# Will this change to a Trainium2 kernel pass its check?

The kernel runs 3 model parts in a row (ditl, santa, persimmon) on the 8 cores of one Trainium2 chip. It is written with Tile and Bass and kept as a source tree under src/, which a build step joins into one file. The check builds it, runs it in the instruction-level simulator with the race detector on, and compares the outputs with a reference. The source before the change passes.

## The change

~~~diff
--- a/src/santa/layer.py
+++ b/src/santa/layer.py
@@ -44,25 +44,44 @@
     weights.up(env, (2, 3))
     at = {name: env.pack_b.at[name][0] for name in env.pack_b.at}
     env.b_up, gains = at["b_up"], (at["g_m"], at["b_m"])
-    env.gains = gains
-    env.rest, one = out.Products(env, m, 0, (1, 3, 6, 7)), ln.Second(env, m, 1, c.power3)
-    with tc.collective(replica_groups=ALL, shared_outs=[m.h2s1[:]], sems=1) as cc:
-        out.products(env, env.rest, 3, 1)
+    landing = [getattr(m, f"zo0{n}")[:] for n in range(4)] + [m.h2s1[:], m.h2s0[:], env.y0_all[:, :, :]]
+    with tc.collective(replica_groups=ALL, shared_outs=landing, sems=5) as cc:
+        rest, one, two = out.Products(env, m, 0, (1, 3, 6, 7)), ln.Second(env, m, 1, c.power3), ln.Second(env, m, 0, c.power4)
+        out.products(env, rest, 3, 1)
         out.sums(env, m, 1, 0, x, 0)
-        out.products(env, env.rest, 3, 1)
+        out.products(env, rest, 3, 1)
         with section(env, "b_ln2", 0) as s:
             out.add(env, m, s, 1, 1, x)
             one.spread(s)
             turns = iter((2, 2, 2, 0))
-            one.level(s, lambda: env.rest.run(s, next(turns), dve=False))
+            one.level(s, lambda: rest.run(s, next(turns), dve=False))
             env.nc.tensor.wait_ge(s.dve.sem, s.dve.n)
             one.turn(s, gains)
-        exchange.gather(cc, 0, m.h2s1[:], m.h21[:], "R p k i -> S p R k i")
-    env.stream.behind(m.h21)
-    weights.down(env)
-    persimmon.coefficients(env)
-    persimmon.turn_keys(env, range(12), 0)
-    out.add_bias(env, m, 1, 6)
+        exchange.gather(cc, 2, m.h2s1[:], m.h21[:], "R p k i -> S p R k i")
+        for i in range(4):
+            give(cc, 0, m, 0, i)
+        env.stream.behind(m.h21)
+        weights.down(env)
+        persimmon.coefficients(env)
+        persimmon.turn_keys(env, range(12), 0)
+        out.add_bias(env, m, 1, 6)
+        ffn.up(env, m, 1, 0, env.b_up)
+        env.stream.pause()
+        ffn.up(env, m, 1, 1, env.b_up)
+        env.stream.pause()
+        out.sums(env, m, 0, 0, x, 0)
+        ditl.finish(env, cc, 4)
+        with section(env, "b_ln2b", 1) as s:
+            out.add(env, m, s, 0, 1, x)
+            two.spread(s)
+        ffn.up(env, m, 1, 2, env.b_up, two.level)
+        env.stream.pause()
+        with section(env, "b_ln2c", 1) as s:
+            two.turn(s, gains)
+        exchange.gather(cc, 3, m.h2s0[:], m.h20[:], "R p k i -> S p R k i")
+        ffn.up(env, m, 1, 3, env.b_up)
+        env.stream.pause()
+        out.add_bias(env, m, 0, 4)
 def down(env, cc, slot, g, nb, between=None, then=None):
     m = env.santa
     part = ffn.down(env, m, g, nb, between)
@@ -78,38 +97,19 @@
     with exchange.on_core_0(env):
         env.nc.sync.dma_start(out=env.outs[1][384 * g : 384 * g + 384, cols].rearrange("(r i) f -> r i f", i=48), in_=env.y1[g][nb])
 def block_1(env):
-    tc, m, stream, x, two = env.tc, env.santa, env.stream, env.ditl.y, ln.Second(env, env.santa, 0, env.consts.power4)
-    landing = [getattr(m, f"zo0{n}")[:] for n in range(4)] + [m.h2s0[:], env.y0_all[:, :, :], m.z0[:], m.z1[:]]
+    tc, m, stream = env.tc, env.santa, env.stream
+    landing = [m.z0[:], m.z1[:], m.z2[:], m.z3[:], env.y1[1][0:2]]
     with tc.collective(replica_groups=ALL, shared_outs=landing, sems=6) as cc:
-        for i in range(4):
-            give(cc, 0, m, 0, i)
-        ffn.up(env, m, 1, 0, env.b_up)
-        stream.pause()
-        ffn.up(env, m, 1, 1, env.b_up)
-        stream.pause()
-        ditl.finish(env, cc, 3)
-        ffn.up(env, m, 1, 2, env.b_up)
-        stream.pause()
-        out.sums(env, m, 0, 0, x, 1)
-        ffn.up(env, m, 1, 3, env.b_up, lambda s: (out.add(env, m, s, 0, 1, x), two.spread(s)))
-        stream.pause()
-        with section(env, "b_ln2c", 0) as s:
-            two.level(s)
         ditl.store(env, (0,))
-        send = lambda env: exchange.gather(cc, 2, m.h2s0[:], m.h20[:], "R p k i -> S p R k i")
-        down(env, cc, 4, 1, 0, lambda s, t: two.turn(s, env.gains) if t == 1 else None, send)
-        stream.pause()
-        out.add_bias(env, m, 0, 4)
-        ditl.store(env, (2,))
-        down(env, cc, 5, 1, 1)
-        stream.pause()
-        persimmon.load_projection(env, 0)
-    with tc.collective(replica_groups=ALL, shared_outs=[m.z2[:], m.z3[:], env.y1[1][0:2]], sems=4) as cc:
-        for nb in (2, 3):
-            down(env, cc, nb - 2, 1, nb)
+        for nb in range(4):
+            down(env, cc, nb, 1, nb)
             stream.pause()
-            persimmon.load_projection(env, nb - 1)
-            add_up(env, cc, nb, 1, nb - 2, nb % 2)
+            if nb == 0:
+                ditl.store(env, (2,))
+            else:
+                persimmon.load_projection(env, nb - 1)
+            if nb > 1:
+                add_up(env, cc, 2 + nb, 1, nb - 2, nb % 2)
 def block_0(env):
     tc, m, c, stream = env.tc, env.santa, env.persimmon, env.stream
     with tc.collective(replica_groups=ALL, shared_outs=[c.hs[:], c.xr[:], env.y1[1][2:4], m.z0[:], m.z1[:]], sems=6) as cc:
~~~

## Review

The diff moves four gives, the four ffn.up calls of group 1, the group-0 sums and the second LayerNorm from block_1 into the earlier collective of src/santa/layer.py, and renumbers slots. This look at the file named in the hunk headers asks how give, down, add_up and the collectives stand before the change, and which slots and semaphores they use.

~~~text
$ cat -n src/santa/layer.py | sed -n '1,80p'
1	from src.common import exchange, warm
2	from src.common.section import section
3	from src.common.types import ALL
4	from src.ditl import layer as ditl
5	from src.persimmon import layer as persimmon
6	from src.persimmon import weights as persimmon_weights
7	from src.santa import attention, ffn, fold, ln, out, plan, qkv, weights
8	def load(env):
9	    env.santa = env.arena.table("b", plan.TABLE)
10	    env.pack_b = fold.load(env, env.santa)
11	    out.build(env, env.santa)
12	def early(env):
13	    nc, m = env.nc, env.santa
14	    env.pack_b.turn(nc, env.arena.bank(3), env.consts.ident)
15	    fold.bias(env, m)
16	    weights.out(env)
17	def give(cc, slot, m, g, i):
18	    nb = out.ORDER[i]
19	    zs = [getattr(m, f"zo{g}{n}")[:] for n in out.ORDER[i - 1 : i + 1]] if i % 2 else None
20	    exchange.scatter(cc, slot + i // 2, getattr(m, f"zo{g}{nb}")[:], getattr(m, f"po{g}{nb}")[:], "R (S i) t f -> S (R i) t f", i=16, wait=i % 2 == 1, acquire=zs)
21	def attention_half(env):
22	    tc, m, x, c = env.tc, env.santa, env.ditl.y, env.consts
23	    landing = [m.xs0[:], m.xs1[:], m.kvs[:]] + [getattr(m, f"zo1{n}")[:] for n in range(4)]
24	    with tc.collective(replica_groups=ALL, shared_outs=landing, sems=5) as cc:
25	        warm.up(env, 2, 7)
26	        ln.first(env, m, x)
27	        exchange.gather(cc, 0, m.xs1[:], m.xt[:, 1], "R p k i -> S p R k i")
28	        env.pack_b.out(env.nc, m.cols[:], "b_q", "b_m")
29	        fold.bias_out(env, m)
30	        qkv.keys_values(env, m)
31	        exchange.gather(cc, 1, m.kvs[:], m.kv[:], "R p k t -> S p R k t")
32	        exchange.gather(cc, 2, m.xs0[:], m.xt[:, 0], "R p k i -> S p R k i")
33	        out.load(env, m)
34	        persimmon.load(env)
35	        env.stream.behind(m.xt, m.kv)
36	        persimmon_weights.keys(env)
37	        weights.up(env, (0, 1))
38	        warm.up(env, 24, 3)
39	        qkv.later(env, m)
40	        attention.run(env, m, out.Products(env, m, 1, (1, 3)))
41	        for i in range(4):
42	            give(cc, 3, m, 1, i)
43	    env.stream.behind(*(getattr(m, f"po1{n}") for n in range(4)))
44	    weights.up(env, (2, 3))
45	    at = {name: env.pack_b.at[name][0] for name in env.pack_b.at}
46	    env.b_up, gains = at["b_up"], (at["g_m"], at["b_m"])
47	    env.gains = gains
48	    env.rest, one = out.Products(env, m, 0, (1, 3, 6, 7)), ln.Second(env, m, 1, c.power3)
49	    with tc.collective(replica_groups=ALL, shared_outs=[m.h2s1[:]], sems=1) as cc:
50	        out.products(env, env.rest, 3, 1)
51	        out.sums(env, m, 1, 0, x, 0)
52	        out.products(env, env.rest, 3, 1)
53	        with section(env, "b_ln2", 0) as s:
54	            out.add(env, m, s, 1, 1, x)
55	            one.spread(s)
56	            turns = iter((2, 2, 2, 0))
57	            one.level(s, lambda: env.rest.run(s, next(turns), dve=False))
58	            env.nc.tensor.wait_ge(s.dve.sem, s.dve.n)
59	            one.turn(s, gains)
60	        exchange.gather(cc, 0, m.h2s1[:], m.h21[:], "R p k i -> S p R k i")
61	    env.stream.behind(m.h21)
62	    weights.down(env)
63	    persimmon.coefficients(env)
64	    persimmon.turn_keys(env, range(12), 0)
65	    out.add_bias(env, m, 1, 6)
66	def down(env, cc, slot, g, nb, between=None, then=None):
67	    m = env.santa
68	    part = ffn.down(env, m, g, nb, between)
69	    if then:
70	        then(env)
71	    exchange.scatter(cc, slot, getattr(m, f"z{nb}")[:], part[:], "R (S i) t f -> S (R i) t f", i=16)
72	def add_up(env, cc, slot, g, nb, which, b=None):
73	    m, dst = env.santa, env.y1[g][nb]
74	    y = ffn.add_up(env, m, g, nb, which, 4 + nb % 2 if b is None else b, env.persimmon.work if g else None)
75	    exchange.to_core_0(env, cc, slot, [dst[r] for r in range(8)], y, dst)
76	def store(env, g, nb):
77	    cols = slice(nb * 512, (nb + 1) * 512)
78	    with exchange.on_core_0(env):
79	        env.nc.sync.dma_start(out=env.outs[1][384 * g : 384 * g + 384, cols].rearrange("(r i) f -> r i f", i=48), in_=env.y1[g][nb])
80	def block_1(env):
~~~

Lines 17-20 show that give uses slot + i // 2, with wait only on odd i, and its acquire names two zo tiles; lines 49-60 show the old narrow collective. The moved code calls exchange.gather, exchange.scatter through give, and exchange.to_core_0. This look asks how exchange counts its semaphores and what wait and acquire do.

~~~text
$ cat -n src/common/exchange.py | sed -n '1,70p'
1	from contextlib import contextmanager
2	from concourse import mybir
3	from concourse.replica_groups import get_cc_xor_peer_info
4	from src.common.types import CORES
5	class Due:
6	    total = {}
7	def _land(cc, slot, inc, wait, acquire, sources=()):
8	    key = (id(cc), slot)
9	    Due.total[key] = Due.total.get(key, 0) + inc
10	    if wait:
11	        cc.wait_inc(cc.sems[slot], Due.total.pop(key), acquire=acquire if isinstance(acquire, list) else [acquire], acquire_for_writing=list(sources))
12	def gather(cc, slot, dst, src, pattern, wait=True, acquire=None):
13	    inc = cc.remote_dma_broadcast_einops(dst, src, remote_sem=cc.sems[slot], repeat=pattern)
14	    _land(cc, slot, inc, wait, dst if acquire is None else acquire)
15	def scatter(cc, slot, dst, src, pattern, wait=True, acquire=None, **sizes):
16	    inc = cc.remote_dma_broadcast_einops(dst, src, remote_sem=cc.sems[slot], rearrange=pattern, sizes=sizes or None)
17	    _land(cc, slot, inc, wait, dst if acquire is None else acquire)
18	def to_core_0(env, cc, slot, dst, src, whole):
19	    for arm in env.tc.SwitchCoreId([mybir.EngineType.Pool], n=128):
20	        rank = arm.logical % CORES
21	        peers = [get_cc_xor_peer_info(arm.logical - rank + r, r, node_id_4=arm.node_id_4) for r in range(CORES)]
22	        to = peers[rank]
23	        cc.remote_dma(dst[rank], src, remote_sem=cc.sems[slot], pid=to.peer_pid, routing_id=to.peer_routing_id, dma_engine_mask=to.peer_dma_mask)
24	        if rank == 0:
25	            cc.wait_inc(cc.sems[slot], sum(p.peer_dma_mask.bit_count() for p in peers), acquire=[whole])
26	def from_core_7(env, cc, slot, dst, src):
27	    for arm in env.tc.SwitchCoreId([mybir.EngineType.Pool], n=128):
28	        rank = arm.logical % CORES
29	        peers = [get_cc_xor_peer_info(arm.logical - rank + 7, 7 ^ r, node_id_4=arm.node_id_4) for r in range(CORES)]
30	        for r, to in enumerate(peers if rank == 7 else ()):
31	            cc.remote_dma(dst, src(r), remote_sem=cc.sems[slot], pid=to.peer_pid, routing_id=to.peer_routing_id, dma_engine_mask=to.peer_dma_mask)
32	        cc.wait_inc(cc.sems[slot], peers[rank].peer_dma_mask.bit_count(), acquire=[dst])
33	@contextmanager
34	def on_core_0(env):
35	    with env.tc.If(env.pid == 0):
36	        yield
~~~

Lines 7-17 show that a scatter without wait sends and adds its increment to Due.total for its slot, and the later wait pops the sum, so slots 0 and 1 serve zo0 pairs, 2 h2s1, 3 h2s0 and 4 ditl.finish. From the landing list of the diff: which table rows and readers of zo, po, h2s, h2, y0_all and power4 does src/ hold, and where are they placed?

~~~text
$ grep -rnE 'zo[01{]|po[01{]|h2s|h2[01{]|y0_all|power[34]|TABLE|"zo|"po' src
src/ditl/layer.py:26:    m = env.ditl = env.arena.table("a", plan.TABLE)
src/ditl/layer.py:75:    exchange.to_core_0(env, cc, slot, [env.y0_all[r] for r in range(8)], m.y[:], env.y0_all[:, :, :])
src/ditl/layer.py:81:            env.nc.sync.dma_start(out=rows.rearrange("i r f -> r i f"), in_=env.y0_all[:, p : p + n, :])
src/ditl/plan.py:3:TABLE = {
src/common/section.py:2:ENGINES = ("pe", "act", "dve", "pool", "sp")
src/common/consts.py:3:TABLE = {
src/common/consts.py:4:    **{f"power{i}": ([P, 2], F32, 207 * KB - 256 + 32 * i) for i in range(5)},
src/common/consts.py:24:    nc, c = env.nc, env.arena.table("const", TABLE)
src/common/env.py:8:        self.y0_all = self.nc.dram_tensor("y0_all", [8, 128, 1024], BF16)
src/santa/layer.py:9:    env.santa = env.arena.table("b", plan.TABLE)
src/santa/layer.py:19:    zs = [getattr(m, f"zo{g}{n}")[:] for n in out.ORDER[i - 1 : i + 1]] if i % 2 else None
src/santa/layer.py:20:    exchange.scatter(cc, slot + i // 2, getattr(m, f"zo{g}{nb}")[:], getattr(m, f"po{g}{nb}")[:], "R (S i) t f -> S (R i) t f", i=16, wait=i % 2 == 1, acquire=zs)
src/santa/layer.py:23:    landing = [m.xs0[:], m.xs1[:], m.kvs[:]] + [getattr(m, f"zo1{n}")[:] for n in range(4)]
src/santa/layer.py:43:    env.stream.behind(*(getattr(m, f"po1{n}") for n in range(4)))
src/santa/layer.py:48:    env.rest, one = out.Products(env, m, 0, (1, 3, 6, 7)), ln.Second(env, m, 1, c.power3)
src/santa/layer.py:49:    with tc.collective(replica_groups=ALL, shared_outs=[m.h2s1[:]], sems=1) as cc:
src/santa/layer.py:60:        exchange.gather(cc, 0, m.h2s1[:], m.h21[:], "R p k i -> S p R k i")
src/santa/layer.py:61:    env.stream.behind(m.h21)
src/santa/layer.py:81:    tc, m, stream, x, two = env.tc, env.santa, env.stream, env.ditl.y, ln.Second(env, env.santa, 0, env.consts.power4)
src/santa/layer.py:82:    landing = [getattr(m, f"zo0{n}")[:] for n in range(4)] + [m.h2s0[:], env.y0_all[:, :, :], m.z0[:], m.z1[:]]
src/santa/layer.py:99:        send = lambda env: exchange.gather(cc, 2, m.h2s0[:], m.h20[:], "R p k i -> S p R k i")
src/santa/plan.py:5:TABLE = {
src/santa/plan.py:35:    **{f"po1{i}": ([128, 3, 512], BF16, SLOTS[5 + i // 2] + i % 2 * 3 * KB) for i in range(4)},
src/santa/plan.py:36:    **{f"po0{i}": ([128, 3, 512], BF16, A + (18, 21, 28, 31)[i] * KB) for i in range(4)},
src/santa/plan.py:37:    **{f"zo{g}{i}": ([128, 3, 512], BF16, SLOTS[8 + 2 * g + i // 2] + i % 2 * 3 * KB) for g in range(2) for i in range(4)},
src/santa/plan.py:42:    "h21": ([128, 16, 48], BF16, A + 24 * KB),
src/santa/plan.py:43:    "h20": ([128, 16, 48], BF16, A + 25 * KB + 512),
src/santa/plan.py:44:    "h2s1": ([128, 8, 16, 48], BF16, A + 40 * KB),
src/santa/plan.py:45:    "h2s0": ([128, 8, 16, 48], BF16, A + 52 * KB),
src/santa/ln.py:38:        xn, h2 = ((m.xn20, m.h20), (m.xn21, m.h21))[g]
src/santa/ffn.py:9:    nc, a, h2s = env.nc, env.arena, (m.h2s0, m.h2s1)[g]
src/santa/ffn.py:16:                    last = nc.tensor.matmul(bank[:, 0:384], ws[k // 4][:, k % 4, n * 128 : (n + 1) * 128], h2s[:, :, k, :], start=k == 0, stop=k == cfg.KT - 1)
src/santa/ffn.py:25:        s.free(s.pe, h2s, *ws)
src/santa/out.py:25:            bank, part = self.env.arena.bank(b), getattr(m, f"po{g}{nb}")
src/santa/out.py:44:    zs = [getattr(m, f"zo{g}{pair + 2 * h}") for h in range(2)]
src/persimmon/layer.py:5:    m = env.persimmon = env.arena.table("c", plan.TABLE)
src/persimmon/plan.py:4:TABLE = {
src/persimmon/plan.py:38:    "power": ([128, 2], F32, T + 6912 + 160),
~~~

The grep placed the zo tiles at src/santa/plan.py:37 in SLOTS, po0 at line 36, and h21, h20, h2s1, h2s0 at lines 42-45 relative to A. From those hits: what else lies on those bytes in the same table, such as the xn tiles of src/santa/ln.py:38, the ffn tiles, the z tiles and the weights?

~~~text
$ cat -n src/santa/plan.py | sed -n '1,75p'
1	from src.common.types import BF16, F32, KB
2	A = 4 * KB
3	T = A + 196 * KB
4	SLOTS = [A + (100 + 8 * i) * KB for i in range(12)]
5	TABLE = {
6	    "wf": ([128, 8, 512], BF16, A + 44 * KB),
7	    "ga": ([128, 2, 2, 8], BF16, A + 58 * KB + 512),
8	    "ga32": ([128, 2, 2, 8], F32, A + 58 * KB + 576),
9	    "fold": ([128, 2, 256], F32, A + 59 * KB),
10	    "rows": ([44, 128], BF16, A + 96 * KB),
11	    "cols": ([128, 44], F32, T + 6688),
12	    "bias": ([128, 4], F32, T + 6880),
13	    "work": ([128, 64], F32, A + 8 * KB),
14	    "brow": ([128, 1024], BF16, A),
15	    "xn": ([128, 1024], BF16, A + 6 * KB),
16	    "xt": ([128, 2, 8, 48], BF16, A + 40 * KB),
17	    "xs0": ([128, 8, 8, 48], BF16, A + 12 * KB),
18	    "xs1": ([128, 8, 8, 48], BF16, A + 18 * KB),
19	    "kv": ([128, 2, 96], BF16, A + 42 * KB),
20	    "kvs": ([128, 8, 2, 96], BF16, A + 64 * KB),
21	    "q": ([128, 2, 768], BF16, A + 28 * KB),
22	    "kt": ([128, 768], BF16, A + 31 * KB),
23	    "vt": ([128, 768], BF16, A + 32 * KB + 512),
24	    "v": ([128, 6, 128], BF16, A + 34 * KB),
25	    "p": ([128, 3, 768], BF16, A + 18 * KB),
26	    "pt": ([128, 2, 768], BF16, A + 24 * KB),
27	    "mixq": ([128, 2, 128], BF16, A + 52 * KB),
28	    "nm": ([128, 12], F32, A + 52 * KB + 512),
29	    "sums": ([128, 12], F32, A + 52 * KB + 576),
30	    "rec": ([128, 12], F32, A + 52 * KB + 640),
31	    "mix0": ([128, 2, 384], BF16, A + 3 * KB + 512),
32	    "mix1": ([128, 2, 384], BF16, A + 2 * KB),
33	    "pairs32": ([128, 128], F32, A + 27 * KB),
34	    "pairs16": ([128, 128], BF16, A + 27 * KB + 512),
35	    **{f"po1{i}": ([128, 3, 512], BF16, SLOTS[5 + i // 2] + i % 2 * 3 * KB) for i in range(4)},
36	    **{f"po0{i}": ([128, 3, 512], BF16, A + (18, 21, 28, 31)[i] * KB) for i in range(4)},
37	    **{f"zo{g}{i}": ([128, 3, 512], BF16, SLOTS[8 + 2 * g + i // 2] + i % 2 * 3 * KB) for g in range(2) for i in range(4)},
38	    "x11": ([128, 1024], F32, A + 12 * KB),
39	    "x10": ([128, 1024], F32, A + 16 * KB),
40	    "xn21": ([128, 1024], BF16, A + 36 * KB),
41	    "xn20": ([128, 1024], BF16, A + 2 * KB),
42	    "h21": ([128, 16, 48], BF16, A + 24 * KB),
43	    "h20": ([128, 16, 48], BF16, A + 25 * KB + 512),
44	    "h2s1": ([128, 8, 16, 48], BF16, A + 40 * KB),
45	    "h2s0": ([128, 8, 16, 48], BF16, A + 52 * KB),
46	    **{f"hid{g}{i}": ([128, 2, 384], BF16, A + (28 + 6 * g) * KB + 1536 * i) for g in range(2) for i in range(4)},
47	    **{f"part1{i}": ([128, 3, 512], BF16, (A + 20 * KB, SLOTS[11], SLOTS[11] + 3 * KB)[i]) for i in range(3)},
48	    **{f"part0{i}": ([128, 3, 512], BF16, A + (52 + 3 * i) * KB) for i in range(4)},
49	    **{f"z{i}": ([128, 3, 512], BF16, A + (64 + 3 * i) * KB) for i in range(4)},
50	    "ya": ([128, 512], BF16, A + 5 * KB),
51	    "yb": ([128, 512], BF16, A + 6 * KB),
52	}
~~~

The grep showed that src/santa/ffn.py:9-25 reads h2s0 or h2s1 and frees it with the weights ws at line 25. From the diff, two.level is passed to ffn.up without a lambda: what does ffn.up call it with and where, which banks and semaphores does it use, and which tiles does it free?

~~~text
$ cat -n src/santa/ffn.py | sed -n '1,60p'
1	from src.common.groups import Groups
2	from src.common.section import section
3	from src.common.types import ACT, ADD
4	from src.santa import config as cfg
5	def gelu(env, m, s, g, n, bank, bias):
6	    out = getattr(m, f"hid{g}{n // 2}")[:, n % 2, :].rearrange("p (t s i) -> p s t i", t=3, s=8)
7	    return env.nc.scalar.activation(out, bank[:, 0:384].rearrange("p (s t i) -> p s t i", s=8, t=3), ACT.Gelu_apprx_tanh, bias=m.cols[:, bias + n : bias + n + 1])
8	def up(env, m, g, part, bias, between=None):
9	    nc, a, h2s = env.nc, env.arena, (m.h2s0, m.h2s1)[g]
10	    ws = [env.stream.get(f"b_up{j}") for j in range(4)]
11	    with section(env, f"b_up{g}{part}", part % 2) as s:
12	        groups = Groups(env, s, (4, 5))
13	        for n in (2 * part, 2 * part + 1):
14	            def matmuls(bank):
15	                for k in range(cfg.KT):
16	                    last = nc.tensor.matmul(bank[:, 0:384], ws[k // 4][:, k % 4, n * 128 : (n + 1) * 128], h2s[:, :, k, :], start=k == 0, stop=k == cfg.KT - 1)
17	                return last
18	            groups.run(matmuls, (nc.scalar, s.act, lambda bank: [gelu(env, m, s, g, n, bank, bias)]))
19	            s.free(s.act, a.psum[4 + n % 2])
20	            if between and n % 2 == 0:
21	                between(s)
22	        if g == 0 and part == 3:
23	            nc.scalar.preload_act_table(ACT.Exp)
24	        env.stream.go(nc.tensor)
25	        s.free(s.pe, h2s, *ws)
26	        s.free(s.act, getattr(m, f"hid{g}{part}"), m.cols)
27	def down(env, m, g, nb, between=None):
28	    nc, a, hids = env.nc, env.arena, [getattr(m, f"hid{g}{i}") for i in range(4)]
29	    part = getattr(m, f"part{g}{nb % (4, 3)[g]}")
30	    ws = [env.stream.get(f"b_down{j}") for j in range(4)]
31	    with section(env, f"b_down{g}{nb}", nb % 2) as s:
32	        groups = Groups(env, s, (6, 7) if nb % 2 == 0 else (7, 6))
33	        for t in range(3):
34	            def matmuls(bank):
35	                for k in range(cfg.HID):
36	                    last = nc.tensor.matmul(bank, hids[k // 2][:, k % 2, t * 128 : (t + 1) * 128], ws[k // 2][:, k % 2, nb * 512 : (nb + 1) * 512], start=k == 0, stop=k == cfg.HID - 1)
37	                return last
38	            groups.run(matmuls, (nc.scalar, s.act, lambda bank: [nc.scalar.copy(part[:, t, :], bank)]))
39	            if between:
40	                between(s, t)
41	            s.free(s.act, a.psum[groups.banks[t % 2]])
42	        env.stream.go(nc.tensor)
43	        s.free(s.pe, *hids, *ws)
44	        s.free(s.act, part)
45	    return part
46	def add_up(env, m, g, nb, which, b, stats=None):
47	    nc, a, fold, rows = env.nc, env.arena, env.consts.fold, slice(64 * (nb // 2), 64 * (nb // 2) + 48)
48	    z, ps, cols = getattr(m, f"z{nb}"), env.arena.bank(b), slice(nb % 2 * 512, nb % 2 * 512 + 512)
49	    y, x1 = (m.ya, m.yb)[nb % 2], (m.x10, m.x11)[g]
50	    with section(env, f"b_sum{g}{nb}", which) as s:
51	        for t in range(3):
52	            last = nc.tensor.matmul(ps[rows], fold[:, t, :], z[:, t, :], start=t == 0, stop=t == 2)
53	        if g == 0 and nb == 3:
54	            env.stream.go(nc.tensor)
55	        nc.vector.wait_ge(s.pe.sem, s.pe.up(last))
56	        n = s.dve.up(nc.vector.tensor_tensor(out=y[rows], in0=ps[rows], in1=x1[rows, cols], op=ADD))
57	        s.free(s.dve, *a.banks(b))
58	        if stats is not None:
59	            nc.vector.wait_ge(s.dve.sem, n)
60	            s.dve.up(nc.vector.bn_stats(out=stats[rows, 6 * (nb % 2) : 6 * (nb % 2) + 6], in_=y[rows]))
~~~

The grep showed src/santa/ln.py:38 picking the pair xn20 and h20 or xn21 and h21 by group. From the diff, ln.Second is now split over sections b_ln2b, ffn.up and b_ln2c: which waits, banks and tiles do spread, level and turn use, and what crosses from one section to the next?

~~~text
$ cat -n src/santa/ln.py | sed -n '1,75p'
1	from src.common import norm, warm
2	from src.common.section import section
3	from src.common.types import ACT, ADD, BF16, MUL
4	from src.santa import config as cfg
5	from src.santa import out
6	def halves(ap):
7	    return ap.rearrange("p k (g i) -> p g k i", g=2)[:, :, :, 0:48]
8	def first(env, m, x):
9	    nc, c, a = env.nc, env.consts, env.arena
10	    with section(env, "b_ln1") as s:
11	        ready = norm.normalise(nc, s, m.xn[:], norm.chunks(x), m.work, 3, cfg.EPS, c.minus_half, c.power2, idle=warm.pace(env, 7))[-1]
12	        banks = norm.places(env, 0, 8)
13	        one, two = norm.turn(nc, s, banks, [m.xn[:, k:1024:8] for k in range(8)], c.ident[:], [ready] * 2)
14	        for i, (eng, up, n, lo, hi, copy) in enumerate(((nc.vector, s.dve, one, 0, 5, nc.vector.tensor_copy), (nc.scalar, s.act, two, 5, 8, nc.scalar.copy))):
15	            eng.wait_ge(s.pe.sem, n)
16	            src = halves(a.bank(i).bitcast(BF16)[:, 0 : (hi - lo) * 128].rearrange("p (k t) -> p k t", k=hi - lo))
17	            up.up(copy(m.xt[:, :, lo:hi, :], src))
18	        nc.scalar.preload_act_table(ACT.Exp)
19	        s.free(s.dve, x, m.xn, m.work, m.xt, c.power2, *a.banks(0))
20	        s.free(s.act, m.xt, *a.banks(0))
21	        s.free(s.pe, c.ident, m.xn, c.ones, c.blocks, *a.banks(7))
22	        s.free(s.pool, c.power2, c.minus_half)
23	class Second:
24	    def __init__(self, env, m, g, power):
25	        self.env, self.m, self.g, self.nc, self.w, self.power = env, m, g, env.nc, out.work(m, g), power
26	    def spread(self, s):
27	        norm.square(self.nc, s, self.w, 2)
28	        s.free(s.dve, self.m.work)
29	    def level(self, s, idle=lambda: None):
30	        m, c, g = self.m, self.env.consts, self.g
31	        x1, xn = ((m.x10, m.xn20), (m.x11, m.xn21))[g]
32	        norm.level(self.nc, s, xn[:], norm.chunks(x1), self.w, 2, cfg.EPS, c.minus_half, self.power, m.pairs32, self.env.arena.bank(0), idle)
33	        s.free(s.pe, m.pairs32)
34	        s.free(s.dve, x1, xn, m.work, self.power, *self.env.arena.banks(0))
35	        s.free(s.pool, self.power, c.minus_half)
36	    def turn(self, s, cols):
37	        nc, m, c, a, g = self.nc, self.m, self.env.consts, self.env.arena, self.g
38	        xn, h2 = ((m.xn20, m.h20), (m.xn21, m.h21))[g]
39	        for b, ks in ((0, range(0, 5)), (2, range(5, 8))):
40	            tiles = [a.bank(b).bitcast(BF16)[:, 128 * i : 128 * i + 128] for i in range(len(ks))]
41	            for dst, k in zip(tiles, ks):
42	                last = nc.tensor.transpose(dst, xn[:, 128 * k : 128 * k + 128], c.ident[:])
43	            n = s.pe.up(last)
44	            (nc.vector, nc.scalar)[b // 2].wait_ge(s.pe.sem, n)
45	            for src, k in zip(tiles, ks):
46	                for h in range(2):
47	                    tile = k + 8 * h
48	                    gain, shift = (m.cols[:, i + tile : i + tile + 1] for i in cols)
49	                    if b == 0:
50	                        s.dve.up(nc.vector.tensor_scalar(out=h2[:, tile, :], in0=src[:, 64 * h : 64 * h + 48], scalar1=gain, scalar2=shift, op0=MUL, op1=ADD))
51	                    else:
52	                        s.act.up(nc.scalar.activation(h2[:, tile, :], src[:, 64 * h : 64 * h + 48], ACT.Identity, bias=shift, scale=gain))
53	        s.free(s.pe, xn, c.ident)
54	        s.free(s.dve, h2, m.cols, *a.banks(0))
55	        s.free(s.act, h2, m.cols, *a.banks(2))
~~~

The three reads show h2s0 on A+52 KB to A+64 KB, x10 on A+16 to 20 KB over po00 on A+18 to 21 KB, part10 for both nb 0 and 3, zo00 to zo03 in SLOTS[8] and SLOTS[9], and between called once in an ffn.up that is given one. Open hazards: po00 overwritten, part10 overwritten, SLOTS held by weights at collective entry, and parity of b_ln2c and b_up13. From section(env, name, 1): how are semaphores shared between sections of one parity?

~~~text
$ cat -n src/common/section.py | sed -n '1,75p'
1	from contextlib import contextmanager
2	ENGINES = ("pe", "act", "dve", "pool", "sp")
3	class Count:
4	    def __init__(self, sem):
5	        self.sem, self.n = sem, 0
6	    def up(self, inst, by=1):
7	        inst.then_inc(self.sem, by)
8	        self.n += by
9	        return self.n
10	class Section:
11	    def __init__(self, sems, done):
12	        self.done = done
13	        for name, sem in zip(ENGINES, sems):
14	            setattr(self, name, Count(sem))
15	    def free(self, count, *tensors, at=None):
16	        self.done.setdefault((count.sem, count.n if at is None else at), []).extend(t[:] for t in tensors)
17	@contextmanager
18	def section(env, name, which=0):
19	    done = {}
20	    s = Section(env.sems[which], done)
21	    with env.tc.tile_critical(name=name, done=done):
22	        yield s
23	        for e in ENGINES:
24	            c = getattr(s, e)
25	            if c.n:
26	                done.setdefault((c.sem, c.n), [])
~~~

The plan rows of src/santa/plan.py:5-52 leave the writers of x10 and of po0 unnamed. From out.sums, out.add, out.products and out.work in the diff and src/santa/ln.py:25: which tiles, banks and section parities do these use, when are they freed, and which weights must still be held while the landing tiles zo0 are claimed?

~~~text
$ cat -n src/santa/out.py | sed -n '1,80p'
1	from src.common import bias
2	from src.common.section import section
3	from src.common.types import ADD
4	ORDER = (0, 2, 1, 3)
5	def load(env, m):
6	    halves = [env.ins[name][h : h + 1024] for name in ("santa_b_o", "santa_b_down") for h in (0, 1024)]
7	    bias.load(env.nc.sync, m.brow, halves)
8	def build(env, m):
9	    nc, c = env.nc, env.consts
10	    for lo in (0, 64):
11	        rows = slice(lo, lo + 64)
12	        wide = lambda t: t[rows, rows].unsqueeze(1).broadcast_to([64, 2, 64])
13	        nc.vector.tensor_scalar_mul(m.pairs32[rows].rearrange("p (b f) -> p b f", b=2), wide(c.ident32), 0.5)
14	        nc.vector.tensor_copy(m.pairs16[rows].rearrange("p (b f) -> p b f", b=2), wide(c.ident))
15	class Products:
16	    def __init__(self, env, m, g, banks):
17	        self.env, self.m, self.g, self.banks, self.at, self.busy = env, m, g, banks, 0, {}
18	    def run(self, s, n, dve=True):
19	        nc, m, g, w, mix = self.env.nc, self.m, self.g, self.env.stream.get("b_o"), (self.m.mix0, self.m.mix1)[self.g]
20	        for _ in range(n):
21	            nb, j, b = ORDER[self.at // 3], self.at % 3, self.banks[self.at % len(self.banks)]
22	            count, value, before = self.busy.get(b, (None, 0, None))
23	            if before is s:
24	                nc.tensor.wait_ge(count.sem, value)
25	            bank, part = self.env.arena.bank(b), getattr(m, f"po{g}{nb}")
26	            for h in range(2):
27	                last = nc.tensor.matmul(bank, mix[:, h, 128 * j : 128 * j + 128], w[:, h, 512 * nb : 512 * nb + 512], start=h == 0, stop=h == 1)
28	            eng, count, copy = ((nc.scalar, s.act, nc.scalar.copy), (nc.vector, s.dve, nc.vector.tensor_copy))[self.at % 2 and dve]
29	            eng.wait_ge(s.pe.sem, s.pe.up(last))
30	            self.busy[b] = (count, count.up(copy(part[:, j, :], bank)), s)
31	            s.free(count, part, self.env.arena.psum[b])
32	            self.at += 1
33	        s.free(s.pe, mix, w)
34	def products(env, p, n, which):
35	    with section(env, "b_out", which) as s:
36	        p.run(s, n)
37	def add(env, m, s, g, pair, x):
38	    nc, c, b = env.nc, env.consts, 4 + 2 * (1 - g) + pair
39	    ps, own, cols = env.arena.bank(b), slice(64 * g, 64 * g + 64), slice(512 * pair, 512 * pair + 512)
40	    nc.tensor.matmul(ps, m.pairs16[own], x[own, cols], start=True, stop=False, skip_group_check=True)
41	    halves = [(h, slice(64 * h, 64 * h + 48)) for h in range(2)]
42	    for h, rows in halves:
43	        nc.tensor.matmul(ps[rows], c.ones[32 * h : 32 * h + 1, 0:48], m.brow[32 * h : 32 * h + 1, cols], start=False, stop=False, skip_group_check=True)
44	    zs = [getattr(m, f"zo{g}{pair + 2 * h}") for h in range(2)]
45	    for t in range(3):
46	        for h, rows in halves:
47	            last = nc.tensor.matmul(ps[rows], c.fold[:, t, :], zs[h][:, t, :], start=False, stop=t == 2, skip_group_check=True)
48	    nc.vector.wait_ge(s.pe.sem, s.pe.up(last))
49	    n = s.dve.up(nc.vector.bn_stats(out=work(m, g)[:, 6 * pair : 6 * pair + 6], in_=ps))
50	    nc.scalar.wait_ge(s.dve.sem, n)
51	    x1 = (m.x10, m.x11)[g]
52	    s.act.up(nc.scalar.copy(x1[:, cols], ps))
53	    s.free(s.pe, m.pairs16, x, m.brow, c.ones, c.fold, *zs)
54	    s.free(s.dve, m.work)
55	    s.free(s.act, x1, *env.arena.banks(b))
56	def work(m, g):
57	    return m.work[:, 32 * g : 32 * g + 32]
58	def sums(env, m, g, pair, x, which):
59	    with section(env, "b_x1", which) as s:
60	        add(env, m, s, g, pair, x)
61	def add_bias(env, m, g, first):
62	    nc, a, c, x1 = env.nc, env.arena, env.consts, (m.x10, m.x11)[g]
63	    with section(env, "b_bd", 0) as s:
64	        for pair in range(2):
65	            b, cols = first + pair, slice(512 * pair, 512 * pair + 512)
66	            for h in range(2):
67	                p = slice(64 + 32 * h, 65 + 32 * h)
68	                last = nc.tensor.matmul(a.bank(b)[64 * h : 64 * h + 64], c.ones[p, 0:64], m.brow[p, cols], start=True, stop=True)
69	            nc.vector.wait_ge(s.pe.sem, s.pe.up(last))
70	            s.dve.up(nc.vector.tensor_tensor(out=x1[:, cols], in0=a.bank(b), in1=x1[:, cols], op=ADD))
71	            s.free(s.dve, *a.banks(b))
72	        s.free(s.pe, m.brow, c.ones)
73	        s.free(s.dve, x1)
~~~

The landing list claims SLOTS[8] and SLOTS[9] (zo0) at collective entry, while weights.up ((2, 3)) before it and weights.down after it fill slots. From SLOTS at src/santa/plan.py:4 and weights.up in the diff: which places in src/ load stream weights, and into which slots by number do b_up, b_down, b_o and the later weights go?

~~~text
$ grep -rnE 'SLOTS|slots|stream\.(load|put|get|behind|pause|go|add)|def (behind|pause|go|get|put|load|up|down|out)\b|b_up|b_down|b_out|remote_dma' src
src/ditl/layer.py:19:    for name in ("b_mod", "b_up"):
src/ditl/layer.py:21:    bias.load(nc.sync, m.brow, [env.ins[name][:] for name in ("ditl_b_o", "ditl_b_down")])
src/ditl/layer.py:41:        pack.out(nc, m.bmod[:], "b_mod", "b_up")
src/ditl/layer.py:47:        env.stream.behind(m.xt)
src/ditl/layer.py:65:    env.stream.behind(m.mix0, m.mix1)
src/ditl/mod.py:5:def load(env, m):
src/ditl/mod.py:20:    nc, c, n, w = env.nc, env.consts, TILES[part], env.stream.get(f"a_mod{part}")
src/ditl/weights.py:4:    env.stream.load(f"a_mod{part}", [128, cols.stop - cols.start], lambda t: [(t[:], env.ins["ditl_w_mod"][:, cols])], slot=(0, 6)[part])
src/ditl/weights.py:5:def rows(env, name, slots, js=None):
src/ditl/weights.py:6:    for j in js if js is not None else range(len(slots)):
src/ditl/weights.py:7:        env.stream.load(f"a_{name}{j}", [128, 4, 1024], lambda t, j=j: [(t[:], tiled(env.ins[f"ditl_w_{name}"], 4 * j, 4))], slot=slots[j])
src/ditl/weights.py:9:    env.stream.load("a_qkv", [128, 3, 8, 128], lambda t: [(t[:, i], env.ins[f"ditl_w_{n}"].rearrange("(p k) c -> p k c", k=8)) for i, n in enumerate("qkv")], slot=2)
src/ditl/weights.py:10:def out(env):
src/ditl/weights.py:12:def up(env, js):
src/ditl/weights.py:15:        env.stream.load(f"a_up{j}", [128, 8, 512], lambda t, part=part: [(t[:], tiled(env.ins["ditl_w_up"], 0, 8, part))], slot=(10, 11, 0, 1, 2, 3, 4, 5)[j])
src/ditl/weights.py:16:def down(env, js):
src/ditl/ffn.py:8:def up(env, m):
src/ditl/ffn.py:13:            ps, w, hid = a.bank(4 + j % 4), env.stream.get(f"a_up{j}"), hidden(m)[j // 2]
src/ditl/ffn.py:31:def down(env, m):
src/ditl/ffn.py:37:            w = env.stream.get(f"a_down{k // 4}")
src/ditl/ffn.py:46:                s.free(s.pe, env.stream.get(f"a_down{k // 4}"))
src/ditl/ffn.py:53:        s.free(s.pe, *hidden(m), m.brow, c.ones, *(env.stream.get(f"a_down{j}") for j in (6, 7)))
src/ditl/qkv.py:5:def load(env, m):
src/ditl/qkv.py:15:    nc, a, c, w = env.nc, env.arena, env.consts, env.stream.get("a_qkv")
src/ditl/out.py:16:    ws = [env.stream.get(f"a_o{j}") for j in range(2)]
src/ditl/pipeline.py:13:    def out(self, k):
src/main.py:13:        "santa_w_up": (None, EIGHT), "santa_b_up": (EIGHT,), "santa_w_down": (EIGHT, None),
src/common/warm.py:11:def up(env, n, bank, which=0):
src/common/bias.py:1:def load(eng, rows, vectors):
src/common/section.py:6:    def up(self, inst, by=1):
src/common/stream.py:3:SLOTS = 12
src/common/stream.py:9:        self.sems = [env.tc.alloc_semaphore(f"slot{i}") for i in range(SLOTS + 3)]
src/common/stream.py:12:    def behind(self, *sources):
src/common/stream.py:17:    def pause(self):
src/common/stream.py:24:    def go(self, engine):
src/common/stream.py:26:    def load(self, name, shape, srcs, slot):
src/common/stream.py:27:        at = RING + slot * SLOT if slot < SLOTS else CACHE + (slot - SLOTS) * SLOT
src/common/stream.py:36:    def get(self, name):
src/common/columns.py:5:    def load(self, eng, name, vector):
src/common/columns.py:13:    def out(self, nc, dst, first, last):
(115 lines in all)
~~~

Section lines show a semaphore set chosen by which; out.py puts x10 behind zo0 reads and shows b_o read by the rest products, which the diff now runs after zo0 is claimed. The last grep stopped at 40 of 115 lines before santa's weights. Restricted to slot numbers: in which slots do b_o, b_up, b_down and others lie, and does RING make slots 8 and 9 the zo0 bytes?

~~~text
$ grep -rnE 'slot=|SLOT\b|RING|CACHE =|weights\.(down|up|out|keys)|slots\[|rows\(env, "' src
src/ditl/layer.py:49:        weights.out(env)
src/ditl/layer.py:50:        weights.up(env, range(0, 6))
src/ditl/layer.py:66:    weights.up(env, (6, 7))
src/ditl/layer.py:67:    weights.down(env, (0, 1))
src/ditl/layer.py:71:    weights.down(env, range(2, 8))
src/ditl/weights.py:4:    env.stream.load(f"a_mod{part}", [128, cols.stop - cols.start], lambda t: [(t[:], env.ins["ditl_w_mod"][:, cols])], slot=(0, 6)[part])
src/ditl/weights.py:7:        env.stream.load(f"a_{name}{j}", [128, 4, 1024], lambda t, j=j: [(t[:], tiled(env.ins[f"ditl_w_{name}"], 4 * j, 4))], slot=slots[j])
src/ditl/weights.py:9:    env.stream.load("a_qkv", [128, 3, 8, 128], lambda t: [(t[:, i], env.ins[f"ditl_w_{n}"].rearrange("(p k) c -> p k c", k=8)) for i, n in enumerate("qkv")], slot=2)
src/ditl/weights.py:11:    rows(env, "o", (8, 9))
src/ditl/weights.py:15:        env.stream.load(f"a_up{j}", [128, 8, 512], lambda t, part=part: [(t[:], tiled(env.ins["ditl_w_up"], 0, 8, part))], slot=(10, 11, 0, 1, 2, 3, 4, 5)[j])
src/ditl/weights.py:17:    rows(env, "down", (7, 6, 10, 11, 0, 1, 2, 3), js)
src/common/stream.py:2:SLOT = 8 * KB
src/common/stream.py:4:RING = 104 * KB
src/common/stream.py:5:CACHE = 80 * KB
src/common/stream.py:27:        at = RING + slot * SLOT if slot < SLOTS else CACHE + (slot - SLOTS) * SLOT
src/santa/layer.py:16:    weights.out(env)
src/santa/layer.py:36:        persimmon_weights.keys(env)
src/santa/layer.py:37:        weights.up(env, (0, 1))
src/santa/layer.py:44:    weights.up(env, (2, 3))
src/santa/layer.py:62:    weights.down(env)
src/santa/weights.py:4:    load("b_kv", [128, 2, 2, 8, 128], lambda t: [(t[:, i], ins[n].rearrange("(h p k) c -> p h k c", **shape)) for i, n in enumerate(("santa_w_k", "santa_w_v"))], slot=8)
src/santa/weights.py:5:    load("b_q", [128, 2, 8, 256], lambda t: [(t[:], ins["santa_w_q"].rearrange("(h p k) c -> p h k c", **shape))], slot=9)
src/santa/weights.py:7:    env.stream.load("b_o", [128, 2, 2048], lambda t: [(t[:], tiled(env.ins["santa_w_o"], 0, 2))], slot=7)
src/santa/weights.py:10:        env.stream.load(f"b_up{j}", [128, 4, 1024], lambda t, j=j: [(t[:], tiled(env.ins["santa_w_up"], 4 * j, 4))], slot=j)
src/santa/weights.py:13:        env.stream.load(f"b_down{j}", [128, 2, 2048], lambda t, j=j: [(t[:], tiled(env.ins["santa_w_down"], 2 * j, 2))], slot=4 + j)
src/persimmon/layer.py:19:    weights.out(env)
src/persimmon/weights.py:4:        env.stream.load(f"c_k{j}", [128, 8, 512], lambda t, j=j: [(t[:], w[:, 8 * j : 8 * j + 8, :])], slot=12 + j)
src/persimmon/weights.py:8:        env.stream.load(f"c_v{j}", [128, 8, 512], lambda t, j=j: [(t[:], w[:, 8 * j : 8 * j + 8, :])], slot=8 + j)
src/persimmon/weights.py:11:    env.stream.load(f"c_w{n}", [128, 16, 256], lambda t: [(t[:], env.ins[f"persimmon_w_{n}"].rearrange("(p k) c -> p k c", k=16))], slot=9 + i)
src/persimmon/weights.py:13:    env.stream.load("c_o", [128, 16, 256], lambda t: [(t[:], env.ins["persimmon_w_o"].rearrange("(k p) c -> p k c", p=128))], slot=11)
~~~

The diff claims h2s0 (A+52 to 64 KB, src/santa/plan.py:45) before persimmon.coefficients and persimmon.turn_keys run, and z2 and z3 (A+70 to 76 KB, line 49) earlier too. The first grep pointed to the table in src/persimmon/plan.py:4. This look asks which tiles of that table lie on those bytes.

~~~text
$ cat -n src/persimmon/plan.py | sed -n '1,60p'
1	from src.common.types import BF16, F32, KB
2	A = 4 * KB
3	T = A + 196 * KB
4	TABLE = {
5	    "xn": ([128, 1024], BF16, A + 34 * KB),
6	    "h": ([128, 16, 48], BF16, A + 38 * KB),
7	    "hs": ([128, 16, 48], BF16, A + 40 * KB),
8	    "t": ([128, 768], F32, A),
9	    "qkv": ([48, 2, 4, 64], F32, A),
10	    "qd": ([48, 4, 2, 64], BF16, A + 3 * KB),
11	    "v": ([48, 4, 64], BF16, A + 39 * KB + 512),
12	    "rot": ([48, 2, 4, 64], F32, A + 26 * KB),
13	    "t2": ([48, 2, 4, 64], F32, A + 10 * KB),
14	    "sel": ([128, 192, 8], F32, A + 40 * KB),
15	    "px": ([128, 24, 9, 8], BF16, A + 46 * KB),
16	    "rec": ([128, 192], F32, A + 50 * KB),
17	    "u": ([128, 192], BF16, A + 51 * KB),
18	    "vp": ([64, 192], F32, A + 34 * KB),
19	    "mixes": ([128, 8, 2, 48], BF16, A + 36 * KB + 512),
20	    "ys": ([48, 8, 256], BF16, A),
21	    "bias": ([48, 3, 256], BF16, T),
22	    "base": ([48, 256], F32, T + 1536),
23	    "xr": ([48, 256], BF16, T + 2560),
24	    "bo": ([48, 256], BF16, T + 3072),
25	    "y": ([48, 256], BF16, T + 2560),
26	    "qm": ([128, 24, 2, 8], BF16, T + 4096),
27	    "s9": ([128, 24, 9], F32, T + 4864),
28	    "p9": ([128, 24, 9], BF16, T + 5728),
29	    "e9": ([128, 24, 9], F32, A + 34 * KB + 768),
30	    "small": ([128, 4, 32], F32, A + 35 * KB + 608),
31	    "mix": ([128, 2, 48], BF16, A + 9 * KB + 256),
32	    "gb": ([128, 2, 16], BF16, A + 9 * KB + 448),
33	    "gains": ([48, 2, 64], BF16, A + 9 * KB + 512),
34	    "angle": ([48, 2, 16], BF16, A + 9 * KB + 768),
35	    "cf": ([48, 2, 64], F32, T + 3584),
36	    "sf": ([48, 2, 32], F32, A + 8 * KB + 512),
37	    "work": ([128, 32], F32, A + 8 * KB + 768),
38	    "power": ([128, 2], F32, T + 6912 + 160),
39	    "ss": ([48, 24], F32, A + 9 * KB),
40	    "newc": ([48, 2, 4, 16], F32, T + 6176),
41	}
~~~

The lines put b_o in slot 7, b_up in 0 to 3, b_down from 4, RING at 104 KB equal to A+100 KB, and show no persimmon tile on A+52 to 64 KB or A+64 to 76 KB; persimmon sel, px, rec, u end below A+52 KB. From two.level inside ffn.up with Groups(env, s, (4, 5)): which counts and waits do the shared norm, Groups and stream helpers take on one section's semaphores?

~~~text
$ grep -rnE 'wait_ge|\.up\(|def (level|square|run|pause|behind|go|turn|places)|tc\.|self\.(done|busy|at|n)\b' src/common
src/common/norm.py:3:    return s.dve.up(nc.vector.bn_stats(out=work[:, 6 * i : 6 * i + 6], in_=x))
src/common/norm.py:6:    nc.vector.wait_ge(s.dve.sem, s.dve.n)
src/common/norm.py:8:    n = s.dve.up(nc.vector.bn_aggr(out=w[:, at : at + 2], in_=w[:, :at]))
src/common/norm.py:9:    nc.vector.wait_ge(s.dve.sem, n)
src/common/norm.py:10:    n = s.dve.up(nc.vector.tensor_scalar(out=v, in0=w[:, at + 1 : at + 2], scalar1=eps, scalar2=None, op0=ADD))
src/common/norm.py:12:    nc.gpsimd.wait_ge(s.dve.sem, n)
src/common/norm.py:13:    n = s.pool.up(nc.gpsimd.tensor_tensor(out=r, in0=v, in1=minus_half[rows], op=POW))
src/common/norm.py:15:    nc.vector.wait_ge(s.pool.sem, n)
src/common/norm.py:16:    return [s.dve.up(nc.vector.tensor_scalar(out=out[:, i * 512 : (i + 1) * 512], in0=part, scalar1=w[:, at : at + 1], scalar2=r, op0=SUB, op1=MUL))
src/common/norm.py:18:def square(nc, s, w, groups):
src/common/norm.py:20:    nc.vector.wait_ge(s.dve.sem, s.dve.n)
src/common/norm.py:21:    n = s.dve.up(nc.vector.bn_aggr(out=w[:, at : at + 2], in_=w[:, :at]))
src/common/norm.py:22:    nc.vector.wait_ge(s.dve.sem, n)
src/common/norm.py:24:    s.dve.up(nc.vector.scalar_tensor_tensor(out=v, in0=m, scalar=m, in1=v, op0=MUL, op1=ADD))
src/common/norm.py:25:def level(nc, s, out, x, w, groups, eps, minus_half, power, pairs, bank, idle=lambda: None):
src/common/norm.py:29:    nc.tensor.wait_ge(s.dve.sem, s.dve.n)
src/common/norm.py:30:    n = s.pe.up(nc.tensor.matmul(bank[:, 0:2], pairs[:], w[:, at : at + 2], start=True, stop=True))
src/common/norm.py:31:    nc.vector.wait_ge(s.pe.sem, n)
src/common/norm.py:32:    step = lambda inst: nc.vector.wait_ge(s.dve.sem, s.dve.up(inst))
src/common/norm.py:36:    n = s.dve.up(nc.vector.tensor_scalar(out=v, in0=neg, scalar1=-1.0, scalar2=eps, op0=MUL, op1=ADD))
src/common/norm.py:37:    nc.gpsimd.wait_ge(s.dve.sem, n)
src/common/norm.py:38:    n = s.pool.up(nc.gpsimd.tensor_tensor(out=r, in0=v, in1=minus_half[:], op=POW))
src/common/norm.py:40:    nc.vector.wait_ge(s.pool.sem, n)
src/common/norm.py:41:    nc.vector.wait_ge(s.act.sem, acts)
src/common/norm.py:43:        s.dve.up(nc.vector.tensor_scalar(out=out[:, i * 512 : (i + 1) * 512], in0=part, scalar1=mean, scalar2=r, op0=SUB, op1=MUL))
src/common/norm.py:47:def places(env, first, n):
src/common/norm.py:49:def turn(nc, s, banks, cols, ident, ready):
src/common/norm.py:52:            nc.tensor.wait_ge(s.dve.sem, ready[k // 4])
src/common/norm.py:55:            yield s.pe.up(last)
src/common/warm.py:7:        env.nc.tensor.wait_ge(count.sem, count.n)
src/common/warm.py:16:        s.pe.up(last)
src/common/section.py:5:        self.sem, self.n = sem, 0
src/common/section.py:8:        self.n += by
src/common/section.py:9:        return self.n
src/common/section.py:12:        self.done = done
src/common/section.py:16:        self.done.setdefault((count.sem, count.n if at is None else at), []).extend(t[:] for t in tensors)
src/common/section.py:21:    with env.tc.tile_critical(name=name, done=done):
src/common/groups.py:3:        self.env, self.s, self.banks, self.at = env, s, banks, 0
src/common/groups.py:5:    def run(self, matmuls, *outs):
src/common/groups.py:6:        b = self.banks[self.at % len(self.banks)]
(64 lines in all)
~~~

The grep answers for norm: lines 29-41 of src/common/norm.py wait on the section's own dve, pe, pool and act counts, so level inside b_up12 waits on counts made by PE, DVE, Pool and the earlier gelu. The Groups waits were cut off after line 6 and stay unseen. Open: how a scatter's source such as part10 is released, and same-parity sections. Does the check on the changed kernel bear out a pass?

## Verdict

1. The change claims zo0, h2s0 and y0_all with h2s1 in one earlier collective, moves ffn.up, the group-0 sums and the second LayerNorm into it, and runs four down parts in one collective.
2. Semaphores: give uses slot + i // 2 (layer.py:20), so slots 0 and 1; h2s1 takes 2, h2s0 3, finish 4, within sems=5. block_1 uses 0 to 3 and 4, 5, within sems=6. exchange.py:7-11 counts per collective and slot.
3. Memory: zo0 lies in SLOTS[8] and [9]. b_o is in slot 7, b_up in 0 to 3, b_down from 4 (santa/weights.py:7-13). No row of persimmon/plan.py lies on A+52 to 64 KB or A+64 to 76 KB. Ditl's table was not read; its y was likely clear already.
4. level in b_up12: norm.py:29-41 waits on that section's counts; an act count there covers gelus already issued. x10 and work come from b_x1 and b_ln2b, so their order rests on tile_critical, likely as between the old b_up13 and b_ln2c. Groups' own waits were not seen.
5. b_ln2c and b_up13 share semaphore set 1. Reuse was not read in the library; open, likely ordered.
6. part10 serves nb 0 and 3 in one collective (ffn.py:29). How the source is released was not read. It weighs most; likely Tile tracks it, since x10 over po00 already needed that.
7. Outcome: passes, with 5 and 6 open.

Forecast: passes.

## The check

~~~text
tile_stack_ditl_santa_persimmon.py: 50 modules, 1999 lines
Relative error of output 0 in the simulator: 2.409e-03
Relative error of output 1 in the simulator: 4.862e-03
Relative error of output 2 in the simulator: 5.115e-03
1 passed
~~~

## What the pass rests on

The check passed, so the open points 5 and 6 did not fire, though it does not show why. The merged collective gives h2s1 and h2s0 the separate slots 2 and 3 in src/santa/layer.py. From exchange._land, which calls cc.wait_inc: where in lib/concourse are wait_inc and the local release of a remote_dma source defined?

~~~text
$ grep -rnE 'def wait_inc|acquire_for_writing|def remote_dma|class .*Collective|shared_outs|SemaphoreRace' lib/concourse
(library or docs, not printed)
~~~

The grep answered that the collective context is defined in lib/concourse/tile.py from line 603, with further hits at lines 629 to 692; it did not reach wait_inc there. These lines are to show what the entry of a collective orders.

~~~text
$ cat -n lib/concourse/tile.py | sed -n '603,682p'
(library or docs, not printed)
~~~

The wait_inc of the collective context is still to be found in lib/concourse/tile.py. Which lines hold wait_inc?

~~~text
$ grep -rnE 'wait_inc|_waited|cumulative|running total|sem_totals|expected_' lib/concourse/tile.py
(library or docs, not printed)
~~~

The grep put the start of wait_inc at line 727 of lib/concourse/tile.py. The text read before it says that a send without a local semaphore gets one of Tile's few completion semaphores, which likely bears on the part10 and po00 source question, and that data readiness is declared through the acquire= and acquire_for_writing= arguments of wait_inc. Does the merged collective fail when h2s1 shares slot 0 with the first zo0 pair?

The merged collective keeps h2s1 on slot 2, apart from the zo0 scatters that give puts on slots 0 and 1. A core sends its zo0 parts right after its own h2s1 gather, without waiting for the h2s1 parts of the other cores. With h2s1 on slot 0, zo0 arrivals from a fast core can make up the count that b_up10 needs before a slow core's h2s1 part is there. The wait for h2s1 would then be met by different increments, so the race detector should report it.

~~~diff
--- a/src/santa/layer.py
+++ b/src/santa/layer.py
@@ -57,7 +57,7 @@
             one.level(s, lambda: rest.run(s, next(turns), dve=False))
             env.nc.tensor.wait_ge(s.dve.sem, s.dve.n)
             one.turn(s, gains)
-        exchange.gather(cc, 2, m.h2s1[:], m.h21[:], "R p k i -> S p R k i")
+        exchange.gather(cc, 0, m.h2s1[:], m.h21[:], "R p k i -> S p R k i")
         for i in range(4):
             give(cc, 0, m, 0, i)
         env.stream.behind(m.h21)
~~~

The build likely succeeds and the run should stop with a SemaphoreRace on the slot that h2s1 and the first zo0 pair now share, at the wait of the first reader of h2s1, likely in b_up10.

~~~text
tile_stack_ditl_santa_persimmon.py: 50 modules, 1999 lines
E   concourse.bass_interp.WorkerRaceCondition: Worker process crashed during simulation: 2 (exit code 1), 3 (exit code 1), 4 (exit code 1), 7 (exit code 1), 8 (exit code 1)
E   Worker 2 raised bass_rust.SemaphoreRace: PE (I-14023) waits for semaphore $130 collective_2_88 >= 32, which can be met by core 7 (I-2908) (incremented it to 18), core 6 (I-2908) (incremented it to 20), core 5 (I-2908) (incremented it to 22), core 7 (I-2910) (incremented it to 24), core 4 (I-2908) (incremented it to 26), core 6 (I-2910) (incremented it to 28), core 5 (I-2910) (incremented it to 30), core 6 (I-2911) (incremented it to 32) and also by core 6 (I-2910) (incremented it to 28), core 5 (I-2910) (incremented it to 30), core 6 (I-2911) (incremented it to 32), core 7 (I-2911) (incremented it to 34), core 5 (I-2911) (incremented it to 36), core 4 (I-2910) (incremented it to 38), core 4 (I-2911) (incremented it to 40), core 1 (I-2908) (incremented it to 42): on hardware the wait may pass after either.
E   (The other workers' errors are in this exception's `raised`, and on stderr.)
1 failed
~~~

## Why

The changed collective in src/santa/layer.py gathers h2s1 on slot 2 while give sends the zo0 pairs on slots 0 and 1; this kernel passed. With only the h2s1 gather moved to slot 0, the first zo0 pair adds to the same semaphore, and the run raised SemaphoreRace: on worker 2 (core 1) a PE wait for collective_2_88 >= 32 could be met by two different sets of increments, only the second including core 1's I-2908. This bears out the separate slot for h2s1; the message names neither tile nor section. The runs do not isolate the other slots, part10's reuse, or b_ln2c and b_up13 sharing semaphore set 1. In both versions that passed, h2s1 and the zo0 pairs shared no slot within one collective; with h2s1 and the first pair on slot 0, a wait became ambiguous.

Read before the verdict: src/santa/layer.py:1-80, src/common/exchange.py:1-70, src/santa/plan.py:1-75, src/santa/ffn.py:1-60, src/santa/ln.py:1-75, src/common/section.py:1-75, src/santa/out.py:1-80, src/persimmon/plan.py:1-60.
